# Will this change to a Trainium2 kernel pass its check?

The kernel runs 3 model parts in a row (wan, longf, mobilellm) on the 8 cores of one Trainium2 chip. It is written with Tile and Bass and kept as a source tree under src/, which a build step joins into one file. The check builds it, runs it in the instruction-level simulator with the race detector on, and compares the outputs with a reference. The source before the change passes.

## The change

~~~diff
--- a/src/common/order.py
+++ b/src/common/order.py
@@ -18,4 +18,10 @@
 def once(work, *args):
     work(*args)
     yield
+def pipeline(n, *steps):
+    for i in range(n + max(skew for skew, _ in steps)):
+        for skew, work in steps:
+            if 0 <= i - skew < n:
+                work(i - skew)
+        yield
 
--- a/src/common/softmax.py
+++ b/src/common/softmax.py
@@ -1,42 +1,26 @@
-from src.common.types import ACT, ALU, AXIS, BF16, F32
-def scores(ctx, ps, q, keys, mask=None):
-    nc, m = ctx.nc, ps.shape[0]
-    for k, at, shape in keys:
-        out = ps[:, at:at + _size(shape)]
-        if len(shape) == 2:
-            out = out.rearrange("p (a b) -> p a b", a=shape[0])
-        nc.tensor.matmul(out, q, k, start=True, stop=mask is None)
-        if mask is not None:
-            nc.tensor.matmul(out, ctx.consts.ident[:m, :m], mask[:m, at:at + _size(shape)], start=False, stop=True)
-def _size(shape):
-    n = 1
-    for d in shape:
-        n *= d
-    return n
-def softmax(ctx, ps, p, st, scale):
+from src.common.types import ACT, ALU, AXIS, BF16
+def exponents(ctx, ps, p, st, scale):
     nc = ctx.nc
-    nmax, nbias, total, inv = (st[:, j:j + 1] for j in range(4))
+    nmax, nbias, total = (st[:, j:j + 1] for j in range(3))
     nc.vector.tensor_reduce(nmax, ps, axis=AXIS.X, op=ALU.max, negate=True)
     if isinstance(scale, float):
         nc.vector.tensor_scalar(nbias, nmax, scale, None, op0=ALU.mult)
     else:
         nc.vector.tensor_mul(nbias, nmax, scale)
     nc.scalar.activation(p, ps, ACT.Exp, bias=nbias, scale=scale, accum_out=total)
-    nc.vector.reciprocal(inv, total)
-    nc.vector.tensor_scalar(p, p, inv, None, op0=ALU.mult)
+def divide(ctx, p, st):
+    nc = ctx.nc
+    nc.vector.reciprocal(st[:, 3:4], st[:, 2:3])
+    nc.vector.tensor_scalar(p, p, st[:, 3:4], None, op0=ALU.mult)
 def flip(ctx, ring, p, blocks, out, copy):
-    nc, m = ctx.nc, p.shape[0]
+    nc, m, n = ctx.nc, p.shape[0], blocks[0][1]
     ps = ctx.banks.take(ring, (128, len(blocks), m), BF16)
-    for b, (a, n) in enumerate(blocks):
+    for b, (a, _) in enumerate(blocks):
         nc.tensor.transpose(ps[:n, b, :], p[:, a:a + n], ctx.consts.ident[:m, :m])
-    if all(n == 128 for _, n in blocks):
-        copy(out, ps[:, :, :])
-    else:
-        b = 0
-        while b < len(blocks):
-            e, n = b, blocks[b][1]
-            while e < len(blocks) and blocks[e][1] == n:
-                e += 1
-            copy(out[:n, b:e, :], ps[:n, b:e, :])
-            b = e
+    copy(out, ps[:n, :, :])
+def masked_scores(ctx, ps, q, keys, mask):
+    nc, m = ctx.nc, ps.shape[0]
+    for k, at, n in keys:
+        nc.tensor.matmul(ps[:, at:at + n], q, k, start=at == 0, stop=False)
+    nc.tensor.matmul(ps[:], ctx.consts.ident[:m, :m], mask[:m, :], start=False, stop=True)
 
--- a/src/longf/attention.py
+++ b/src/longf/attention.py
@@ -1,25 +1,36 @@
 from src.common.matmul import accumulate
-from src.common.softmax import flip, scores, softmax
+from src.common.order import pipeline
+from src.common.softmax import divide, exponents, flip, masked_scores
 from src.common.types import ALU, F32
 from src.longf.config import HEADS, SCALE, T, TILE, WINDOW
+S, TR, AV = (4, 5, 6, 7), (2, 3), (0, 1)
 def attend(ctx):
     nc, a, vec = ctx.nc, ctx.arena, ctx.vecs["longf"]
     q, k, v, k_in, v_in, mix, mask = (a[n] for n in ("l_q", "l_k", "l_v", "l_k_in", "l_v_in", "l_mix", "l_mask"))
     tiles = [v_in[:, 0, 0, :], v_in[:, 0, 1, :], v[:, 0, :], v[:, 1, :], v_in[:, 1, 0, :], v_in[:, 1, 1, :]]
-    for h in range(HEADS):
+    ps, p, pT, st, out = {}, {}, {}, {}, {}
+    def scores(u):
+        h, t = divmod(u, 2)
+        i = h // 2
+        ps[u] = ctx.banks.take(S, (TILE, WINDOW), F32)
+        ahead, behind = TILE * (2 - t), TILE * (1 + t)
+        keys = [(k_in[:, 0, i, T - ahead:T], 0, ahead), (k[:, i, :], ahead, T), (k_in[:, 1, i, 0:behind], ahead + T, behind)]
+        masked_scores(ctx, ps[u], q[:, h, TILE * t:TILE * t + TILE], keys, mask[:, t, :])
+    def weights(u):
+        p[u], st[u] = a.next("l_p"), a.next("l_st")
+        exponents(ctx, ps[u][:], p[u][:], st[u], SCALE)
+    def turn(u):
+        divide(ctx, p[u][:], st[u])
+        pT[u] = a.next("l_pT")
+        flip(ctx, TR, p[u][:], [(TILE * j, TILE) for j in range(5)], pT[u][:], nc.vector.tensor_copy if u % 2 else nc.scalar.copy)
+    def sums(u):
+        h, t = divmod(u, 2)
         i, b = divmod(h, 2)
-        out = ctx.banks.take((0, 1), (128, T), F32)
-        for t in range(2):
-            ps = ctx.banks.take((4, 5, 6, 7), (TILE, WINDOW), F32)
-            ahead, behind = TILE * (2 - t), TILE * (1 + t)
-            keys = [(k_in[:, 0, i, T - ahead:T], 0, (ahead,)), (k[:, i, :], ahead, (T,)), (k_in[:, 1, i, 0:behind], ahead + T, (behind,))]
-            scores(ctx, ps, q[:, h, TILE * t:TILE * t + TILE], keys, mask[:, t, :])
-            p, st, pT = a.next("l_p"), a.next("l_st"), a.next("l_pT")
-            softmax(ctx, ps[:], p[:], st, SCALE)
-            flip(ctx, (2, 3), p[:], [(TILE * j, TILE) for j in range(5)], pT[:], nc.vector.tensor_copy)
-            accumulate(nc, out[:, TILE * t:TILE * t + TILE],
-                       [(tiles[t + j][:, 128 * i:128 * i + 128], pT[:, j, :]) for j in range(5)])
-        rows = slice(64 * b, 64 * b + 64)
-        nc.vector.tensor_scalar(mix[rows, i, :], out[rows], vec.col("b_v", i)[rows], None, op0=ALU.add)
-    return mix
+        if t == 0:
+            out[h] = ctx.banks.take(AV, (128, T), F32)
+        accumulate(nc, out[h][:, TILE * t:TILE * t + TILE], [(tiles[t + j][:, 128 * i:128 * i + 128], pT[u][:, j, :]) for j in range(5)])
+        if t:
+            rows = slice(64 * b, 64 * b + 64)
+            nc.vector.tensor_scalar(mix[rows, i, :], out[h][rows], vec.col("b_v", i)[rows], None, op0=ALU.add)
+    yield from pipeline(2 * HEADS, (0, scores), (1, weights), (2, turn), (3, sums))
 
--- a/src/longf/layer.py
+++ b/src/longf/layer.py
@@ -1,3 +1,4 @@
+from src.common.order import drain
 from src.longf import attention, handover, output, qkv, start, sublayer
 RING = (0, 1, 2, 3, 4, 5, 6, 7)
 def prepare(ctx):
@@ -11,9 +12,9 @@
     qkv.project(ctx, RING)
     qkv.halo(ctx)
     ctx.net.retire("l_in", ctx.nc.sync)
-    mix = attention.attend(ctx)
+    drain(attention.attend(ctx))
     ctx.net.retire("l_k", ctx.nc.sync)
     ctx.net.retire("l_v", ctx.nc.sync)
-    x1 = sublayer.attention_out(ctx, mix)
+    x1 = sublayer.attention_out(ctx, ctx.arena["l_mix"])
     sublayer.feed_forward(ctx, x1)
 
--- a/src/mobilellm/attention.py
+++ b/src/mobilellm/attention.py
@@ -1,24 +1,36 @@
 from src.common.matmul import accumulate
-from src.common.softmax import flip, scores, softmax
+from src.common.order import pipeline
+from src.common.softmax import divide, exponents, flip, masked_scores
 from src.common.types import F32
-from src.mobilellm.config import HD, KEYS, KV, RATIO, SCALE, T
+from src.mobilellm.config import HD, HEADS, KEYS, RATIO, SCALE, T
+S, TR, AV = (4, 5, 6, 7), (2, 3), (0, 1)
 def attend(ctx, kv_tiles):
     nc, a = ctx.nc, ctx.arena
     q, mask, mix = (a[n] for n in ("m_q", "m_mask", "m_mix"))
-    for i in range(KV):
-        pT = a.next("m_pT")
-        tile, v_at = slice(T * (i // 2), T * (i // 2) + T), slice(2 * T + HD * i, 2 * T + HD * i + HD)
+    ps, p, pT, st = {}, {}, {}, {}
+    def scores(h):
+        i = h // RATIO
+        tile = slice(T * (i // 2), T * (i // 2) + T)
+        ps[h] = ctx.banks.take(S, (T, KEYS), F32)
+        masked_scores(ctx, ps[h], q[:, h, :], [(kv[:, tile], T * b, T) for b, kv in enumerate(kv_tiles)], mask)
+    def weights(h):
+        p[h], st[h] = a.next("m_p"), a.next("m_st")
+        exponents(ctx, ps[h][:], p[h][:], st[h], SCALE)
+    def turn(h):
+        divide(ctx, p[h][:], st[h])
+        i, j = divmod(h, RATIO)
+        if j == 0:
+            pT[i] = a.next("m_pT")
+        flip(ctx, TR, p[h][:], [(T * b, T) for b in range(4)], pT[i][:, :, j, :], nc.vector.tensor_copy if h % 2 else nc.scalar.copy)
+    def sums(h):
+        i, j = divmod(h, RATIO)
+        if j < RATIO - 1:
+            return
+        out = ctx.banks.take(AV, (HD, RATIO, T), F32)
+        at = slice(2 * T + HD * i, 2 * T + HD * i + HD)
+        accumulate(nc, out[:], [(kv[:, at], pT[i][:, b, :, :]) for b, kv in enumerate(kv_tiles)])
         for j in range(RATIO):
-            ps = ctx.banks.take((4, 5, 6, 7), (T, KEYS), F32)
-            scores(ctx, ps, q[:, RATIO * i + j, :], [(kv[:, tile], T * b, (T,)) for b, kv in enumerate(kv_tiles)], mask)
-            p, st = a.next("m_p"), a.next("m_st")
-            softmax(ctx, ps[:], p[:], st, SCALE)
-            flip(ctx, (2, 3), p[:], [(T * b, T) for b in range(4)], pT[:, :, j, :], nc.vector.tensor_copy)
-        out = ctx.banks.take((0, 1), (HD, RATIO, T), F32)
-        values = [kv[:, v_at] for kv in kv_tiles]
-        accumulate(nc, out[:], [(v, pT[:, b, :, :]) for b, v in enumerate(values)])
-        for j in range(RATIO):
-            h = RATIO * i + j
-            nc.scalar.copy(mix[64 * (h % 2):64 * (h % 2) + 64, h // 2, :], out[:, j, :])
-    return mix
+            g = RATIO * i + j
+            nc.scalar.copy(mix[64 * (g % 2):64 * (g % 2) + 64, g // 2, :], out[:, j, :])
+    yield from pipeline(HEADS, (0, scores), (1, weights), (2, turn), (3, sums))
 
--- a/src/mobilellm/layer.py
+++ b/src/mobilellm/layer.py
@@ -1,4 +1,5 @@
 from src.common.exchange import Send
+from src.common.order import drain
 from src.common.rank0 import store
 from src.mobilellm import attention, qkv, start, sublayer
 from src.mobilellm.config import D
@@ -26,7 +27,8 @@
         ctx.net.land(t, ctx.nc.tensor)
     for name in ("m_in", "m_rows"):
         ctx.net.retire(name, ctx.nc.sync)
-    mix = attention.attend(ctx, kv_tiles)
+    drain(attention.attend(ctx, kv_tiles))
+    mix = ctx.arena["m_mix"]
     for name in ("m_kv_near", "m_kv_far", "m_kv_hop"):
         ctx.net.retire(name, ctx.nc.sync)
     x1 = sublayer.attention_out(ctx, mix)
--- a/src/wan/attention.py
+++ b/src/wan/attention.py
@@ -1,33 +1,30 @@
 from src.common.matmul import accumulate
-from src.common.softmax import flip, softmax
-from src.common.types import ALU, F32
+from src.common.order import pipeline
+from src.common.softmax import divide, exponents, flip
+from src.common.types import F32
 from src.common.vectors import wide
 from src.wan.config import HEADS, T
 S, TR, AV = (4, 6), (3,), (2,)
 def attend(ctx, t, keys, values, mix):
     nc, a, vec = ctx.nc, ctx.arena, ctx.vecs["wan"]
-    q, rq, out, late = a["qT"], a["rq"], {}, None
-    def finish(i, p):
-        pT = a.next("pT")
-        copy = nc.vector.tensor_copy if i % 3 == 2 else nc.scalar.copy
-        flip(ctx, TR, p[:], [(128 * b, 128) for b in range(8)], pT[:], copy)
+    q, rq, ps, p, pT, st, out = a["qT"], a["rq"], {}, {}, {}, {}, {}
+    def scores(i):
+        ps[i] = ctx.banks.take(S, (128, 1024), F32)
+        for b, k in enumerate(keys):
+            nc.tensor.matmul(ps[i][:, T * b:T * b + T], q[:, i, 128 * t:128 * t + 128], k[:, i, :], start=True, stop=True)
+    def weights(i):
+        p[i], st[i] = a.next("p"), a.next("st")
+        exponents(ctx, ps[i][:], p[i][:], st[i], rq[:, t:t + 1])
+    def turn(i):
+        divide(ctx, p[i][:], st[i])
+        pT[i] = a.next("pT")
+        flip(ctx, TR, p[i][:], [(128 * b, 128) for b in range(8)], pT[i][:], nc.vector.tensor_copy if i % 3 == 2 else nc.scalar.copy)
+    def sums(i):
         g, j = divmod(i, 4)
         if j == 0:
             out[g] = ctx.banks.take(AV, (128, 4, 128), F32)
-        accumulate(nc, out[g][:, j, :], [(v[:, 128 * i:128 * i + 128], pT[:, b, :]) for b, v in enumerate(values)])
+        accumulate(nc, out[g][:, j, :], [(v[:, 128 * i:128 * i + 128], pT[i][:, b, :]) for b, v in enumerate(values)])
         if i in (3, 5):
-            n = j + 1
-            nc.vector.tensor_add(mix[:, 4 * g:4 * g + n, :], out[g][:, 0:n, :], wide(vec.col("b_v", 4 * g, n), 128))
-    for i in range(HEADS):
-        ps = ctx.banks.take(S, (128, 1024), F32)
-        for b, k in enumerate(keys):
-            nc.tensor.matmul(ps[:, T * b:T * b + T], q[:, i, 128 * t:128 * t + 128], k[:, i, :], start=True, stop=True)
-        p, st = a.next("p"), a.next("st")
-        softmax(ctx, ps[:], p[:], st, rq[:, t:t + 1])
-        if late:
-            finish(*late)
-        late = (i, p)
-        yield
-    finish(*late)
-    yield
+            nc.vector.tensor_add(mix[:, 4 * g:4 * g + j + 1, :], out[g][:, 0:j + 1, :], wide(vec.col("b_v", 4 * g, j + 1), 128))
+    yield from pipeline(HEADS, (0, scores), (1, weights), (2, turn), (3, sums))
 
--- a/src/wan/cross.py
+++ b/src/wan/cross.py
@@ -1,4 +1,5 @@
 from src.common.matmul import accumulate
+from src.common.order import pipeline
 from src.common.softmax import flip
 from src.common.types import ACT, ALU, AXIS, F32
 from src.common.vectors import wide
@@ -27,37 +28,35 @@
     yield
 def attend(ctx, t, cq, stat, stat_in, rc, mix):
     nc, a, vec = ctx.nc, ctx.arena, ctx.vecs["wan"]
-    ck, cv, units = a["ck"], a["cv"], []
+    ck, cv, ps, p, pT, st, out = a["ck"], a["cv"], {}, {}, {}, {}, {}
     for u in range(3):
-        ps = ctx.banks.take(S, (128, 2, 256), F32)
+        ps[u], st[u] = ctx.banks.take(S, (128, 2, 256), F32), a.next("st")
         for j in range(2):
-            nc.tensor.matmul(ps[:, j, :], cq[:, 2 * u + j, :], ck[:, 2 * u + j, :], start=True, stop=True)
-        st = a.next("st")
-        nc.vector.tensor_reduce(st[:, 0:2], ps[:], axis=AXIS.X, op=ALU.max, negate=True)
-        units.append((ps, st))
-        yield
+            nc.tensor.matmul(ps[u][:, j, :], cq[:, 2 * u + j, :], ck[:, 2 * u + j, :], start=True, stop=True)
+        nc.vector.tensor_reduce(st[u][:, 0:2], ps[u][:], axis=AXIS.X, op=ALU.max, negate=True)
+    yield
     query_scale(ctx, f"cq{t}", ctx.sums[t], stat, stat_in, rc)
-    out = [ctx.banks.take(AV, (128, 4, 128), F32), None]
-    for u, (ps, st) in enumerate(units):
-        p = a.next("p")
-        nc.vector.tensor_scalar(st[:, 2:4], st[:, 0:2], rc[:], None, op0=ALU.mult)
+    def weights(u):
+        p[u] = a.next("p")
+        nc.vector.tensor_scalar(st[u][:, 2:4], st[u][:, 0:2], rc[:], None, op0=ALU.mult)
         for j in range(2):
-            part = p[:, 256 * j:256 * j + 256]
-            nc.scalar.activation(part, ps[:, j, :], ACT.Exp, bias=st[:, 2 + j:3 + j], scale=rc[:], accum_out=st[:, 4 + j:5 + j])
-        nc.vector.reciprocal(st[:, 6:8], st[:, 4:6])
+            nc.scalar.activation(p[u][:, 256 * j:256 * j + 256], ps[u][:, j, :], ACT.Exp, bias=st[u][:, 2 + j:3 + j], scale=rc[:], accum_out=st[u][:, 4 + j:5 + j])
+    def turn(u):
+        nc.vector.reciprocal(st[u][:, 6:8], st[u][:, 4:6])
         for j in range(2):
-            part = p[:, 256 * j:256 * j + 256]
-            nc.vector.tensor_scalar(part, part, st[:, 6 + j:7 + j], None, op0=ALU.mult)
-        pT = a.next("pT")
-        flip(ctx, TR, p[:, 0:512], [(128 * b, 128) for b in range(4)], pT[:, 0:4, :], nc.vector.tensor_copy if u == 1 else nc.scalar.copy)
+            part = p[u][:, 256 * j:256 * j + 256]
+            nc.vector.tensor_scalar(part, part, st[u][:, 6 + j:7 + j], None, op0=ALU.mult)
+        pT[u] = a.next("pT")
+        flip(ctx, TR, p[u][:, 0:512], [(128 * b, 128) for b in range(4)], pT[u][:, 0:4, :], nc.vector.tensor_copy)
+    def sums(u):
         g = u // 2
-        if u == 2:
-            out[1] = ctx.banks.take(AV, (128, 4, 128), F32)
+        if u != 1:
+            out[g] = ctx.banks.take(AV, (128, 4, 128), F32)
         for j in range(2):
             i = 2 * u + j
-            accumulate(nc, out[g][:, i - 4 * g, :], [(cv[:, b, 128 * i:128 * i + 128], pT[:, 2 * j + b, :]) for b in range(2)])
+            accumulate(nc, out[g][:, i - 4 * g, :], [(cv[:, b, 128 * i:128 * i + 128], pT[u][:, 2 * j + b, :]) for b in range(2)])
         if u:
             n = 4 if u == 1 else 2
             nc.vector.tensor_add(mix[:, 4 * g:4 * g + n, :], out[g][:, 0:n, :], wide(vec.col("b_cv", 4 * g, n), 128))
-        yield
+    yield from pipeline(3, (0, weights), (1, turn), (2, sums))
 
~~~

## Review

The diff replaces the softmax loops of longf, mobilellm and wan self attention with a four-stage software pipeline, and those of wan cross attention with one of three stages. The first question is where the tile rings named l_p, l_st, l_pT, m_p, m_st, m_pT, p, st and pT are declared.

~~~text
$ grep -rnE '"(l_p|l_st|l_pT|m_p|m_st|m_pT|p|st|pT)"|def next|def take|def once|def drain|class .*' src
src/wan/cross.py:35:        st = a.next("st")
src/wan/cross.py:42:        p = a.next("p")
src/wan/cross.py:51:        pT = a.next("pT")
src/wan/plan.py:33:        Buf("p", (128, 1024), BF16, "w_att", "w_ln2", copies=3),
src/wan/plan.py:34:        Buf("pT", (128, 8, 128), BF16, "w_att", "w_ln2", copies=2),
src/wan/plan.py:35:        Buf("st", (128, 8), F32, "w_att", "w_ln2", copies=6),
src/wan/attention.py:11:        pT = a.next("pT")
src/wan/attention.py:25:        p, st = a.next("p"), a.next("st")
src/mobilellm/plan.py:19:        Buf("m_p", (128, KEYS), BF16, "m_att", "m_att", copies=3), Buf("m_pT", (128, 4, 3, T), BF16, "m_att", "m_att", copies=2),
src/mobilellm/plan.py:20:        Buf("m_st", (128, 4), F32, "m_att", "m_att", copies=6),
src/mobilellm/attention.py:9:        pT = a.next("m_pT")
src/mobilellm/attention.py:14:            p, st = a.next("m_p"), a.next("m_st")
src/common/arena.py:6:class Buf:
src/common/arena.py:39:class Arena:
src/common/arena.py:48:    def next(self, name):
src/common/arena.py:53:class Banks:
src/common/arena.py:56:    def take(self, ring, shape, dtype):
src/common/stream.py:7:class Load:
src/common/stream.py:15:class Stream:
src/common/order.py:1:def drain(*stages):
src/common/order.py:18:def once(work, *args):
src/common/consts.py:14:class Consts:
src/common/vectors.py:3:class Vectors:
src/common/exchange.py:7:class Send:
src/common/exchange.py:15:class Line:
src/common/exchange.py:21:class Transfer:
src/common/exchange.py:30:class Net:
src/common/context.py:3:class Ctx:
src/longf/plan.py:14:        Buf("l_p", (TILE, WINDOW), BF16, "l_att", "l_att", copies=3), Buf("l_pT", (TILE, 5, TILE), BF16, "l_att", "l_att", copies=3),
src/longf/plan.py:15:        Buf("l_st", (TILE, 4), F32, "l_att", "l_att", copies=6),
src/longf/attention.py:17:            p, st, pT = a.next("l_p"), a.next("l_st"), a.next("l_pT")
src/build.py:43:class Module:
src/build.py:112:            self.edit(n.lineno, line.index(n.name.encode(), line.index(b"class " if isinstance(n, ast.ClassDef) else b"def ", n.col_offset) + 4), n.name, self.prefix + n.name)
~~~

The rings are declared: p and l_p and m_p have 3 copies, the st rings 6, pT and m_pT 2, l_pT 3. The question is how Arena.next and Banks.take hand out copies and PSUM banks.

~~~text
$ cat -n src/common/arena.py | sed -n '1,80p'
1	from dataclasses import dataclass
2	from concourse import bass, mybir
3	BANK = 2048
4	LIMIT = 212_800
5	@dataclass(frozen=True)
6	class Buf:
7	    name: str
8	    shape: tuple
9	    dtype: object
10	    first: str
11	    last: str
12	    copies: int = 1
13	    @property
14	    def slot_bytes(self):
15	        n = 1
16	        for d in self.shape[1:]:
17	            n *= d
18	        return -(-n * mybir.dt.size(self.dtype) // 32) * 32
19	    @property
20	    def bytes(self):
21	        return self.slot_bytes * self.copies
22	def place(bufs, stages):
23	    at = {s: i for i, s in enumerate(stages)}
24	    span = {b.name: (at[b.first], at[b.last]) for b in bufs}
25	    placed = {}
26	    for b in sorted(bufs, key=lambda b: -b.bytes * (1 + span[b.name][1] - span[b.name][0])):
27	        lo, hi = span[b.name]
28	        assert lo <= hi, b.name
29	        taken = sorted((placed[o.name], placed[o.name] + o.bytes) for o in bufs
30	                       if o.name in placed and span[o.name][0] <= hi and lo <= span[o.name][1])
31	        off = 0
32	        for a, z in taken:
33	            if off + b.bytes <= a:
34	                break
35	            off = max(off, z)
36	        assert off + b.bytes <= LIMIT, f"SBUF plan: no room for {b.name}"
37	        placed[b.name] = off
38	    return placed
39	class Arena:
40	    def __init__(self, pool, bufs, stages):
41	        self.pool, self.bufs = pool, {b.name: b for b in bufs}
42	        assert len(self.bufs) == len(bufs), "two buffers of one name"
43	        self.offsets, self.made, self.turn = place(bufs, stages), {}, {}
44	    def __getitem__(self, name):
45	        if name not in self.made:
46	            self.made[name] = self.next(name)
47	        return self.made[name]
48	    def next(self, name):
49	        b = self.bufs[name]
50	        turn = self.turn[name] = self.turn.get(name, -1) + 1
51	        off = self.offsets[name] + b.slot_bytes * (turn % b.copies)
52	        return self.pool.tile(list(b.shape), b.dtype, name=f"{name}_{turn}", offset=off)
53	class Banks:
54	    def __init__(self, pool):
55	        self.pool, self.turn, self.count = pool, {}, 0
56	    def take(self, ring, shape, dtype):
57	        turn = self.turn[ring] = self.turn.get(ring, -1) + 1
58	        self.count += 1
59	        bank = ring[turn % len(ring)]
60	        return self.pool.tile(list(shape), dtype, name=f"ps{self.count}", offset=bank * BANK)
~~~

Arena.next at src/common/arena.py lines 48 to 52 and Banks.take at lines 56 to 60 place tiles at fixed offsets by turn. Hazards to settle: masked_scores starts with start true only at column 0, ring copies reused while live, and PSUM rings reused. How do the docs describe the start flag?

~~~text
$ grep -rnE 'start=|start flag|`start`|pending|zero region|has_written|accumulat' docs
(library or docs, not printed)
~~~

docs/trainium-docs/engines/06-advanced-details.md lines 148 to 159 say that start clears the written bits of a whole bank for the partition quadrants written, and that later writes without start overwrite cleared columns. The question is what config constants decide whether each masked_scores tile fits in one bank, first TILE and WINDOW in src/longf.

~~~text
$ grep -rnE '^[A-Z][A-Z_, ]* = .*|import .*(softmax|scores|flip)|_size\(' src/longf
src/longf/handover.py:2:BLOCK = 32
src/longf/handover.py:3:FIRST = 384
src/longf/config.py:1:D, T, TILE = 768, 160, 80
src/longf/config.py:2:KT = D // 128
src/longf/config.py:3:HEADS, HD = 6, 64
src/longf/config.py:4:OWN = HEADS * HD
src/longf/config.py:5:FF_TILES = 12
src/longf/config.py:6:EPS = 1e-5
src/longf/config.py:7:SCALE = 0.125
src/longf/config.py:8:REACH = 128
src/longf/config.py:9:WINDOW = 5 * TILE
src/longf/config.py:10:FAR = -1e30
src/longf/layer.py:2:RING = (0, 1, 2, 3, 4, 5, 6, 7)
src/longf/plan.py:5:STAGES = ["l_in", "l_qkv", "l_att", "l_o", "l_norm", "l_up", "l_down", "l_out"]
src/longf/sublayer.py:8:RING = (0, 1, 2, 3)
src/longf/attention.py:2:from src.common.softmax import flip, scores, softmax
src/longf/specs.py:1:SIDE = "hbm"
~~~

The constants of mobilellm are not shown yet. The question is what src/mobilellm/config.py defines, in particular whether HEADS exists and how T, KEYS, KV and RATIO relate.

~~~text
$ cat -n src/mobilellm/config.py | sed -n '1,30p'
1	D, T = 1152, 128
2	KT = D // 128
3	SEEN = 768
4	HEADS, KV, HD, RATIO = 9, 3, 64, 3
5	FF_TILES = 12
6	EPS = 1e-6
7	SCALE = 0.125
8	KEYS = 512
9	FAR = -1e30
10	KV_WIDTH = 2 * T + KV * HD
~~~

longf has TILE 80 and WINDOW 400, so a score tile takes 400 times 4 bytes, below BANK 2048; mobilellm has HEADS 9 and KEYS 512, exactly 2048. The question is what docs/trainium-docs/memories/02-psum.md says of start on part of a bank and of unwritten columns.

~~~text
$ grep -rnE 'start|has_written|zero region|quadrant' docs/trainium-docs/memories/02-psum.md
(library or docs, not printed)
~~~

docs/trainium-docs/memories/02-psum.md line 169 describes the simulator's group check, which skip_group_check=True switches off for a matmul: among other things, it allows a bank and quadrant a single open group at a time, and a start-false matmul raises where none is open. What exactly does it reject, seen against three key matmuls with different columns and one mask matmul over all columns?

~~~text
$ cat -n docs/trainium-docs/memories/02-psum.md | sed -n '156,174p'
(library or docs, not printed)
~~~

Whether matmuls of one group with disjoint columns keep emission order is open. Where do the docs say how the scheduler orders instructions on an engine?

~~~text
$ grep -rnE 'in program order|emission order|instruction order|scheduler (re|pick|keep|may|does|order)|never reorder|priority (order|heap|queue)|offset.*(overlap|alias|live)|overlap.*(pool|tile).*(wait|release|live)' docs
(library or docs, not printed)
~~~

docs/trainium-docs/programming-models/02-tile.md line 110 says that Tile's default scheduler keeps dependencies and not the order of emission, and line 303 exempts two matmuls from the bank serialisation within a tensor. So, under the default scheduler, matmuls that no dependency ties could perhaps issue out of the written order. In src/longf/qkv.py, when do the own k, the q and the halo k_in become ready?

~~~text
$ cat -n src/longf/qkv.py | sed -n '1,60p'
1	from src.common.exchange import Send
2	from src.common.matmul import accumulate
3	from src.common.types import ACT, ALU, F32
4	from src.longf.config import KT, OWN, T, TILE
5	def project(ctx, ring):
6	    nc, a, vec = ctx.nc, ctx.arena, ctx.vecs["longf"]
7	    x, q, k, v = a["l_x"], a["l_q"], a["l_k"], a["l_v"]
8	    wq, wk = (ctx.stream.get("l_qk", off, shape=(6, 384)) for off in (0, 2304))
9	    wv = ctx.stream.get("l_vo", shape=(6, 384))
10	    for i in range(3):
11	        ps = ctx.banks.take(ring, (128, T), F32)
12	        accumulate(nc, ps[:], [(wk[:, c, 128 * i:128 * i + 128], x[:, c, :]) for c in range(KT)])
13	        nc.scalar.activation(k[:, i, :], ps[:], ACT.Identity, bias=vec.col("b_k", i))
14	    for t in range(2):
15	        ps = ctx.banks.take(ring, (TILE, OWN), F32)
16	        accumulate(nc, ps[:], [(x[:, c, TILE * t:TILE * t + TILE], wv[:, c, :]) for c in range(KT)])
17	        nc.scalar.copy(v[:, t, :], ps[:])
18	    for i in range(3):
19	        ps = ctx.banks.take(ring, (128, T), F32)
20	        accumulate(nc, ps[:], [(wq[:, c, 128 * i:128 * i + 128], x[:, c, :]) for c in range(KT)])
21	        for b in range(2):
22	            rows = slice(64 * b, 64 * b + 64)
23	            nc.vector.tensor_scalar(q[rows, 2 * i + b, :], ps[rows], vec.col("b_q", i)[rows], None, op0=ALU.add)
24	def halo(ctx):
25	    a = ctx.arena
26	    for name, own, dst in (("l_k", a["l_k"], a["l_k_in"]), ("l_v", a["l_v"], a["l_v_in"])):
27	        def table(r, own=own, dst=dst):
28	            g, s = divmod(r, 2)
29	            return [Send(2 * ((g + 1) % 4) + s, dst[:, 0], own[:], 8), Send(2 * ((g - 1) % 4) + s, dst[:, 1], own[:], 8)]
30	        ctx.net.land(ctx.net.post(name, table, [dst], [own]), ctx.nc.vector)
~~~

The order of issue decides whether the start matmul comes first. The question is whether src/ fixes an engine order by manual_schedule, a scheduler choice or an added dependency, and on which engine each landing waits.

~~~text
$ grep -rnE 'manual_schedule|TileContext|scheduler|add_dep|high_priority|\.land\(|engines=\{|skip_group_check|kv_tiles' src
src/main.py:9:def tile_stack_wan_longf_mobilellm_kernel(tc: tile.TileContext, ins: dict, outs: list) -> None:
src/wan/proj.py:42:    ctx.net.land(t, nc.vector)
src/wan/proj.py:55:    ctx.net.land(t, nc.vector)
src/wan/layer.py:26:    mod.land(ctx, t)
src/wan/layer.py:94:        net.land(t, nc.tensor)
src/wan/mod.py:25:    ctx.net.land(t, nc.vector)
src/mobilellm/handover.py:13:    ctx.net.land(ctx.net.post("m_in", table, [dst], [blocks]), nc.scalar)
src/mobilellm/handover.py:37:    ctx.net.land(ctx.net.post("m_rows", table, [dst], [src]), ctx.nc.vector)
src/mobilellm/layer.py:19:    ctx.net.land(ctx.net.post("y2", table, [hold], [y]), ctx.nc.sync)
src/mobilellm/layer.py:24:    kv_tiles = [ctx.arena["m_kv"], *(t.dsts[0] for t in sent[3:]), sent[2]]
src/mobilellm/layer.py:26:        ctx.net.land(t, ctx.nc.tensor)
src/mobilellm/layer.py:29:    mix = attention.attend(ctx, kv_tiles)
src/mobilellm/attention.py:5:def attend(ctx, kv_tiles):
src/mobilellm/attention.py:13:            scores(ctx, ps, q[:, RATIO * i + j, :], [(kv[:, tile], T * b, (T,)) for b, kv in enumerate(kv_tiles)], mask)
src/mobilellm/attention.py:18:        values = [kv[:, v_at] for kv in kv_tiles]
src/schedule.py:29:    with tc.manual_schedule():
src/schedule.py:37:        ctx.net.land(y0, nc.sync)
src/schedule.py:44:        ctx.net.land(y1, nc.sync)
src/common/residual.py:6:        net.land(t, ctx.nc.vector)
src/longf/handover.py:20:    ctx.net.land(sent, nc.vector)
src/longf/qkv.py:30:        ctx.net.land(ctx.net.post(name, table, [dst], [own]), ctx.nc.vector)
~~~

src/longf/qkv.py line 30 lands the halo on vector, after q is written at lines 18 to 23, so the start matmul can be ready later than the own-key matmul. The grep shows one manual_schedule, at src/schedule.py line 29, with lines 37 and 44 indented below it; lines 30 to 44 were not read in full. What does the check return?

## Verdict

1. The change pipelines four attentions (longf, mobilellm, and wan's self and cross attention); in longf and mobilellm it also merges the mask matmuls and starts each score tile once.
2. Rings: src/common/arena.py lines 48 to 60 rotate copies. A p copy is taken at weights and last used at turn, one step later, with three copies; pT lives from turn to sums with at least two copies; st has six. In the four-stage pipelines a score tile lives one step: two slots in wan's self attention, four in longf and mobilellm. Wan's cross attention takes its three score tiles before its pipeline begins.
3. AV and TR: the single AV bank of wan's self attention is read at i=3 before its next take at i=4; flip copies at once.
4. Group start: a masked score tile is 400 or 512 columns of four bytes, so it fits BANK 2048; 02-psum.md lines 166 to 169 name no error for one start, then disjoint columns of the same group, then an addition over all the columns that this group wrote.
5. Weightiest risk: the order of issue decides whether the start matmul comes first, and longf's first key waits for the halo (src/longf/qkv.py line 30). manual_schedule at src/schedule.py line 29 likely keeps the written order there; its extent is inferred from indentation, so this stays open, weighed as likely safe.

Forecast: passes.

## The check

~~~text
tile_stack_wan_longf_mobilellm.py: 50 modules, 1662 lines
Relative error of output 0 in the simulator: 2.445e-03
Relative error of output 1 in the simulator: 4.971e-03
Relative error of output 2 in the simulator: 5.856e-03
1 passed
~~~

## What the pass rests on

The check passed with relative errors 2.445e-03, 4.971e-03 and 5.856e-03, so the group-start risk did not fire. The question left open is how far manual_schedule at src/schedule.py line 29 extends, and whether longf and mobilellm run inside it.

~~~text
$ cat -n src/schedule.py | sed -n '1,60p'
1	from src.common import consts
2	from src.common.arena import Arena, Banks
3	from src.common.context import Ctx
4	from src.common.exchange import Net
5	from src.common.order import chain, drain
6	from src.common.rank0 import store
7	from src.common.stream import Stream, ring_buf
8	from src.common.types import BF16
9	from src.longf import handover as longf_handover
10	from src.longf import layer as longf
11	from src.longf import output as longf_output
12	from src.longf import plan as longf_plan
13	from src.longf import start as longf_start
14	from src.mobilellm import handover as mobilellm_handover
15	from src.mobilellm import layer as mobilellm
16	from src.mobilellm import plan as mobilellm_plan
17	from src.mobilellm import start as mobilellm_start
18	from src.wan import layer as wan
19	from src.wan import output as wan_output
20	from src.wan import plan as wan_plan
21	def run(tc, ins, outs, sbuf, psum):
22	    nc = tc.nc
23	    stages = wan_plan.STAGES + longf_plan.STAGES + mobilellm_plan.STAGES
24	    arena = Arena(sbuf, [ring_buf(stages), *consts.bufs(stages), *wan_plan.bufs(), *longf_plan.bufs(stages[0]), *mobilellm_plan.bufs(stages[0])], stages)
25	    ctx = Ctx(nc, tc, ins, outs, arena, Banks(psum))
26	    ctx.net, ctx.rank = Net(tc), nc.partition_id()
27	    ctx.stream = Stream(tc, arena, wan_plan.loads(ins) + longf_plan.loads(ins) + mobilellm_plan.loads(ins))
28	    holds = [nc.dram_tensor(f"y{i}_hold", shape, BF16) for i, shape in enumerate(([1024, 1536], [640, 768]))]
29	    with tc.manual_schedule():
30	        ctx.consts = consts.Consts(ctx)
31	        handed = []
32	        wan.run(ctx, lambda: (longf_start.fetches(ctx), mobilellm_start.fetches(ctx)),
33	                chain(longf.prepare(ctx), mobilellm.prepare(ctx)), lambda: handed.append(longf_handover.send(ctx)))
34	        drain(wan_output.rows(ctx))
35	        y0 = wan_output.send(ctx, holds[0])
36	        longf.run(ctx, handed[0])
37	        ctx.net.land(y0, nc.sync)
38	        ctx.net.retire("y0", nc.sync)
39	        longf_output.rows(ctx)
40	        h = mobilellm_handover.columns(ctx)
41	        mobilellm_handover.rows(ctx)
42	        y1 = longf_output.send(ctx, holds[1])
43	        mobilellm.run(ctx, h)
44	        ctx.net.land(y1, nc.sync)
45	    store(ctx, outs[0][:, :], holds[0][:, :])
46	    store(ctx, outs[1][:, :], holds[1][:, :])
47	    mobilellm.store_rows(ctx)
48	    for name in list(ctx.net.open):
49	        ctx.net.retire(name, nc.sync)
~~~

src/schedule.py lines 29 to 44 put wan.run, longf.run and mobilellm.run inside manual_schedule, so the point left open is settled. The question is what order manual_schedule keeps without an engines argument.

~~~text
$ grep -rnE manual_schedule docs/trainium-docs/programming-models/02-tile.md
(library or docs, not printed)
~~~

docs/trainium-docs/programming-models/02-tile.md lines 184 to 194 show that inside a region without engines every engine keeps the written order and data waits stay. Does lib/concourse/bass_interp_rust.pyi carry the wording of the group check for a start false matmul with no open group?

~~~text
$ grep -rnE 'accumulation group|no group|group check|skip_group_check|well-defined onto zeroed|potentially conflicting' lib/concourse/bass_interp_rust.pyi
(library or docs, not printed)
~~~

The question is the exact present text of masked_scores in src/common/softmax.py, whose order of matmuls is the guard to be removed.

~~~text
$ cat -n src/common/softmax.py | sed -n '1,30p'
1	from src.common.types import ACT, ALU, AXIS, BF16
2	def exponents(ctx, ps, p, st, scale):
3	    nc = ctx.nc
4	    nmax, nbias, total = (st[:, j:j + 1] for j in range(3))
5	    nc.vector.tensor_reduce(nmax, ps, axis=AXIS.X, op=ALU.max, negate=True)
6	    if isinstance(scale, float):
7	        nc.vector.tensor_scalar(nbias, nmax, scale, None, op0=ALU.mult)
8	    else:
9	        nc.vector.tensor_mul(nbias, nmax, scale)
10	    nc.scalar.activation(p, ps, ACT.Exp, bias=nbias, scale=scale, accum_out=total)
11	def divide(ctx, p, st):
12	    nc = ctx.nc
13	    nc.vector.reciprocal(st[:, 3:4], st[:, 2:3])
14	    nc.vector.tensor_scalar(p, p, st[:, 3:4], None, op0=ALU.mult)
15	def flip(ctx, ring, p, blocks, out, copy):
16	    nc, m, n = ctx.nc, p.shape[0], blocks[0][1]
17	    ps = ctx.banks.take(ring, (128, len(blocks), m), BF16)
18	    for b, (a, _) in enumerate(blocks):
19	        nc.tensor.transpose(ps[:n, b, :], p[:, a:a + n], ctx.consts.ident[:m, :m])
20	    copy(out, ps[:n, :, :])
21	def masked_scores(ctx, ps, q, keys, mask):
22	    nc, m = ctx.nc, ps.shape[0]
23	    for k, at, n in keys:
24	        nc.tensor.matmul(ps[:, at:at + n], q, k, start=at == 0, stop=False)
25	    nc.tensor.matmul(ps[:], ctx.consts.ident[:m, :m], mask[:m, :], start=False, stop=True)
~~~

The grep in the stub found no wording of the group check. src/common/softmax.py lines 23 to 25 show that the sole start sits on the key at column 0, which every keys list names first. Does issuing that key last, as an engine free to take ready own keys first might, break the scores?

In masked_scores the matmul at column 0 carries the group's start, which clears the written bits of the bank in the partition quadrants it writes; the matmuls without start rely on being issued after it. manual_schedule at src/schedule.py line 29 keeps that written order on the tensor engine; the bank serialisation of 02-tile.md line 303 exempts two matmuls. The patch rotates the keys so that the one with the start comes last among them. The own-key matmul of longf then finds no open group in its bank, or bits left by an earlier tensor, and the simulator should reject it before outputs are compared.

~~~diff
--- a/src/common/softmax.py
+++ b/src/common/softmax.py
@@ -20,7 +20,7 @@
     copy(out, ps[:n, :, :])
 def masked_scores(ctx, ps, q, keys, mask):
     nc, m = ctx.nc, ps.shape[0]
-    for k, at, n in keys:
+    for k, at, n in keys[1:] + keys[:1]:
         nc.tensor.matmul(ps[:, at:at + n], q, k, start=at == 0, stop=False)
     nc.tensor.matmul(ps[:], ctx.consts.ident[:m, :m], mask[:m, :], start=False, stop=True)
 
~~~

The build should succeed; in the run the simulator should raise at src/common/softmax.py line 24, on the first longf score tile, for a start-false matmul: likely the group check, otherwise "potentially conflicting with" an earlier tensor in that bank.

~~~text
tile_stack_wan_longf_mobilellm.py: 50 modules, 1662 lines
E   concourse.bass_interp.WorkerFailure: Worker process crashed during simulation: 7 (exit code 1), 8 (exit code 1)
E   Worker 7 raised RuntimeError: I-14120: start=False matmul into ps169_14119 outside an open accumulation group in that PSUM bank (none started, already stopped, or the data belongs to another group): missing start=True?
E   caused by RuntimeError: in instruction I-14120: OpDebugInfo(OpDebugInfoData { op_name: None, tensorizer_id: None, filename: Some("tile_stack_wan_longf_mobilellm.py"), lineno: Some(355), bass_funcname: Some("common_softmax__masked_scores"), kernel_name: Some("test_tile_stack_wan_longf_mobilellm:timed_kernel"), 
E   (The other workers' errors are in this exception's `raised`, and on stderr.)
1 failed
~~~

## Why

In src/common/softmax.py, masked_scores gives start=True to the key matmul at column 0 of a score tile; the other keys and the mask matmul use start=False. The longf and mobilellm key lists name that key first, and the changed kernel passed. With that key rotated to the end of the keys, the run failed: worker 7 raised in masked_scores on a start=False matmul into ps169_14119 outside an open accumulation group. This bears out that the pass rests on the written order of the keys. The runs do not isolate manual_schedule, which encloses longf.run and mobilellm.run in src/schedule.py, nor the tile rings. To carry away: in these runs, masked scores held where each start=False matmul was written after a start=True matmul of the same tile, and the run failed where start=False matmuls were written first.

Read before the verdict: src/common/arena.py:1-80, src/mobilellm/config.py:1-30, docs/trainium-docs/memories/02-psum.md:156-174, src/longf/qkv.py:1-60.
